# Will this change to a Trainium2 kernel pass its check?

The kernel runs 3 model parts in a row (fastc, vitl, phimoe) on the 8 cores of one Trainium2 chip. It is written with Tile and Bass and kept as a source tree under src/, which a build step joins into one file. The check builds it, runs it in the instruction-level simulator with the race detector on, and compares the outputs with a reference. The source before the change passes.

## The change

~~~diff
--- a/src/vitl/attn.py
+++ b/src/vitl/attn.py
@@ -1,6 +1,8 @@
 from src.common.attend import Shape, attend
 from src.common.base import BF, F32, P, Alu
-from src.common.exchange import scatter
+from src.common.exchange import Opened, scatter
+from src.common.rank0 import ARMS, route
+from src.common.base import CORES, POOL
 from src.common.project import down
 from src.vitl import config as C
 from src.vitl.plan import ATTN_OUT as OUT
@@ -17,9 +19,21 @@
         value=lambda h, i: v[:, i, 1 + 65 * h : 66 + 65 * h], row=None,
         values=lambda out: out[:, 1:129].rearrange("p (h e) -> p h e", h=2), sums=lambda out: out[:, 0:130:129], tiles=[q, k, v, mixed, env.bv], first=[],
     )
+    mine = keep.tile("v_mine", [P, 8, P], BF)
+    probe = keep.tile("v_probe", [1, 8, 16], BF)
+    opened = Opened(kit, [mine[:], probe[:]], 8)
     attend(kit, shape, zone, lambda j: [(mixed[:, j, :], slice(0, P))], env.bv[:])
-    mine = keep.tile("v_mine", [P, 8, P], BF)
-    scatter(kit, [(mine[:], "p R c", mixed[:], "p S c")])
+    scatter(kit, [(mine[:], "p R c", mixed[:], "p S c")], opened=opened)
+    cc = opened.cc
+    for arm in kit.tc.SwitchCoreId([POOL], n=ARMS):
+        rank = arm.logical % CORES
+        if rank:
+            way = route(arm.logical)
+            cc.remote_dma(probe[:, rank, :], mixed[0:1, 7, 0:16], remote_sem=cc.sems[rank], pid=way.peer_pid, routing_id=way.peer_routing_id, dma_engine_mask=way.peer_dma_mask)
+        else:
+            for r in (1, 2, 3, 4, 5, 6, 7):
+                cc.wait_inc(cc.sems[r], route(arm.logical + r).peer_dma_mask.bit_count(), acquire=[probe[:, r, :]], block_collective=True)
+    opened.close()
     meanwhile()
     env.stream.arrival(mine, mine[0:1, 0, 0:1])
     env.stream.cap = "vpast"
~~~

## Review

The diff replaces the scatter in src/vitl/attn.py with one that uses an Opened object made earlier, then adds extra remote transfers from seven ranks to rank 0. How does src/common/exchange.py define Opened and scatter, and what does close do?

~~~text
$ cat -n src/common/exchange.py | sed -n '1,80p'
1	from src.common.base import CORES
2	GROUP = [list(range(CORES))]
3	class Opened:
4	    def __init__(self, kit, buffers, sets=1, **options):
5	        self.context = kit.tc.collective(replica_groups=GROUP, sems=sets, shared_outs=buffers, **options)
6	        self.cc, self.left = self.context.__enter__(), sets
7	    def next(self):
8	        self.left -= 1
9	        return self.cc.sems[len(self.cc.sems) - self.left - 1]
10	    def close(self):
11	        self.context.__exit__(None, None, None)
12	def scatter(kit, *sets, opened=None):
13	    _run(kit, sets, "rearrange", opened)
14	def gather(kit, *sets, opened=None):
15	    _run(kit, sets, "repeat", opened)
16	def _run(kit, sets, form, opened):
17	    opened = opened or Opened(kit, [move[0] for moves in sets for move in moves], len(sets))
18	    cc = opened.cc
19	    for moves in sets:
20	        sem, total = opened.next(), 0
21	        for dst, dst_dims, src, src_dims, *sizes in moves:
22	            sizes = {"R": CORES, "S": CORES} | (sizes[0] if sizes else {})
23	            total += cc.remote_dma_broadcast_einops(dst, src, remote_sem=sem, sizes=sizes, **{form: f"R {src_dims} -> S {dst_dims}"})
24	        cc.wait_inc(sem, total, acquire=[move[0] for move in moves])
25	    if not opened.left:
26	        opened.close()
~~~

Opened enters kit.tc.collective with 8 sets, and scatter takes sems[0] and leaves 7, so it does not close; close is the exit of that context. The changed function is in src/vitl/attn.py and the diff shows part of it. What stands around the changed lines: where does mixed lie, and what follows the scatter?

~~~text
$ cat -n src/vitl/attn.py | sed -n '1,60p'
1	from src.common.attend import Shape, attend
2	from src.common.base import BF, F32, P, Alu
3	from src.common.exchange import scatter
4	from src.common.project import down
5	from src.vitl import config as C
6	from src.vitl.plan import ATTN_OUT as OUT
7	ORDER = [("fill", 0), ("neg", 0), ("pv", 0), ("fill", 1), ("put", 0), ("back", 0), ("put", 1)]
8	def attention(kit, env, y0, zone, keep, meanwhile):
9	    nc, q, k, v = kit.nc, env.q, env.k, env.v
10	    part = lambda h: slice(C.E * h, C.E * h + C.E)
11	    mixed = keep.tile("v_mixed", [P, 8, P], BF)
12	    halves = lambda lo, hi: [[(0, lo, hi), (1, lo, hi)]]
13	    shape = Shape(
14	        name="va", heads=[0, C.E], q_tiles=8, k_tiles=8, scale=0.125, order=ORDER, early=[], warm=0,
15	        fills=halves(0, 512) + halves(512, 1024), stacks=[[(0, range(4)), (1, range(4))], [(0, range(4, 8)), (1, range(4, 8))]],
16	        q=lambda h, j: q[part(h), j, :], raw=lambda h, j: q[part(h), j, :], keys=lambda h, lo, hi: k[part(h)].rearrange("p r c -> p (r c)")[:, lo:hi], k=lambda h, i: k[part(h), i, :],
17	        value=lambda h, i: v[:, i, 1 + 65 * h : 66 + 65 * h], row=None,
18	        values=lambda out: out[:, 1:129].rearrange("p (h e) -> p h e", h=2), sums=lambda out: out[:, 0:130:129], tiles=[q, k, v, mixed, env.bv], first=[],
19	    )
20	    attend(kit, shape, zone, lambda j: [(mixed[:, j, :], slice(0, P))], env.bv[:])
21	    mine = keep.tile("v_mine", [P, 8, P], BF)
22	    scatter(kit, [(mine[:], "p R c", mixed[:], "p S c")])
23	    meanwhile()
24	    env.stream.arrival(mine, mine[0:1, 0, 0:1])
25	    env.stream.cap = "vpast"
26	    env.stream.refill()
27	    x = keep.tile("v_x1", [P, C.D], F32)
28	    for s in range(2):
29	        w = env.stream.get(f"vo{s}")[:].rearrange("p (k n) -> p k n", k=8)
30	        y = kit.arena.bank(f"vo_y{s}", [P, 512], F32, OUT[s])
31	        down(kit, [([y[:]], None)], lambda c, _: mine[:, c, :], lambda c: w[:, c, :], 8, env.row_o[:, s * 512 : (s + 1) * 512])
32	        nc.vector.tensor_tensor(out=x[:, s * 512 : (s + 1) * 512], in0=y[:], in1=y0[:], op=Alu.add)
33	    env.stream.done("vo0", "vo1")
34	    env.stream.refill()
35	    return x
~~~

In attn.py keep holds mixed and mine, and meanwhile follows the scatter. So far keep and zone are printed only as arguments of attention. Where are keep and zone made in src/vitl?

~~~text
$ grep -rnE 'attention\(|keep|zone|TileContext\(|collective_sem|class Arena|\.SetAllocator|tile_pool|meanwhile' src/vitl
src/vitl/layer.py:22:def run(kit, env, y0, rest, publish, meanwhile, beside, keys):
src/vitl/layer.py:24:    keep = arena.right.restart()
src/vitl/layer.py:25:    qkv(kit, env, y0, arena.left.restart(), keep, rest)
src/vitl/layer.py:27:    env.stream.extra(keys, arena.keep.part(0, 8 * 1024))
src/vitl/layer.py:34:        meanwhile()
src/vitl/layer.py:35:    x = attention(kit, env, y0, arena.left.restart(), keep, at_exchange)
src/vitl/layer.py:40:    mlp(kit, env, arena.left, arena.keep, steps, Publisher(kit, full))
src/vitl/mlp.py:8:def start(kit, env, x, zone, send):
src/vitl/mlp.py:10:    env.h = normed(kit, zone, NORM, [lambda: x[:]], [[(ALL, ALL, ALL)]], P, C.KC, lambda c: cols("g_m", c), lambda c: cols("b_m", c), C.EPS, "vm", idle=((12, 7),))
src/vitl/mlp.py:11:    env.bias = zone.tile("vm_bias", [P, 32], F32)
src/vitl/mlp.py:15:    env.xb = zone.tile("vm_xb", [P, C.D], F32)
src/vitl/mlp.py:17:def mlp(kit, env, zone, keep, beside, publisher):
src/vitl/mlp.py:19:    y1 = keep.tile("y1", [P, C.D], BF, at=12 * 1024)
src/vitl/mlp.py:20:    hid = zone.tile("vm_hid", [P, 32, P], BF)
src/vitl/attn.py:8:def attention(kit, env, y0, zone, keep, meanwhile):
src/vitl/attn.py:11:    mixed = keep.tile("v_mixed", [P, 8, P], BF)
src/vitl/attn.py:20:    attend(kit, shape, zone, lambda j: [(mixed[:, j, :], slice(0, P))], env.bv[:])
src/vitl/attn.py:21:    mine = keep.tile("v_mine", [P, 8, P], BF)
src/vitl/attn.py:23:    meanwhile()
src/vitl/attn.py:27:    x = keep.tile("v_x1", [P, C.D], F32)
src/vitl/qkv.py:8:def hidden(kit, env, y0, zone):
src/vitl/qkv.py:10:    z = zone.tile("v_z", [P, 512], BF)
src/vitl/qkv.py:11:    diag = normalize(kit, zone, y0[:], z[:], C.EPS, "vn")
src/vitl/qkv.py:16:    h = zone.tile("v_h", [P, C.KC, P], BF)
src/vitl/qkv.py:20:def qkv(kit, env, y0, zone, keep, between):
src/vitl/qkv.py:22:    env.q, env.k, env.v = keep.tile("vq", [P, 8, P], BF), keep.tile("vk", [P, 8, P], BF), keep.tile("vv", [P, 8, SLOT], BF)
src/vitl/qkv.py:26:    h = hidden(kit, env, y0, zone)
src/vitl/qkv.py:29:        sends[n] = zone.tile("s_" + n, [P, 8, P], BF)
src/vitl/qkv.py:43:    send = zone.tile("s_v", [P, 8, P], BF)
~~~

The tiles vq, vk and vv that attention reads come from src/vitl/qkv.py. Where do its tiles lie?

~~~text
$ cat -n src/vitl/qkv.py | sed -n '1,70p'
1	from src.common.base import BF, F32, P, Act, Alu
2	from src.common.exchange import Opened, scatter
3	from src.common.norm import affine, normalize
4	from src.common.warm import warm
5	from src.vitl import config as C
6	from src.vitl.plan import QKV_NORM as NORM, QKV_QK as QK, QKV_V as V
7	SLOT = 2 * C.E + 4
8	def hidden(kit, env, y0, zone):
9	    nc, cols = kit.nc, env.cols
10	    z = zone.tile("v_z", [P, 512], BF)
11	    diag = normalize(kit, zone, y0[:], z[:], C.EPS, "vn")
12	    warm(kit, 12, 5, "vn")
13	    turned = kit.arena.bank("v_zt", [P, C.HALF, P], F32, NORM)
14	    for c in range(C.HALF):
15	        nc.tensor.matmul(turned[:, c, :], lhsT=z[:, c * P : (c + 1) * P], rhs=diag[:], start=True, stop=True)
16	    h = zone.tile("v_h", [P, C.KC, P], BF)
17	    for c in range(C.KC):
18	        affine(kit, nc.scalar if c < C.HALF else nc.vector, h[:, c, :], turned[:, c % C.HALF, :], cols("g_a", c), cols("b_a", c))
19	    return h
20	def qkv(kit, env, y0, zone, keep, between):
21	    nc, cols, stream, arena = kit.nc, env.cols, env.stream, kit.arena
22	    env.q, env.k, env.v = keep.tile("vq", [P, 8, P], BF), keep.tile("vk", [P, 8, P], BF), keep.tile("vv", [P, 8, SLOT], BF)
23	    nc.gpsimd.memset(env.v[:], 1.0)
24	    recv = env.v[:, :, 2 : 2 + 2 * C.E]
25	    opened = Opened(kit, [env.q[:], env.k[:], recv], 3)
26	    h = hidden(kit, env, y0, zone)
27	    sends, i = {}, 0
28	    for n in "qk":
29	        sends[n] = zone.tile("s_" + n, [P, 8, P], BF)
30	        for m in range(8):
31	            w = stream.get(f"v{n}{m // 4}")[:].rearrange("p (k n) -> p k n", k=8)
32	            out = arena.bank(f"{n}ps{m}", [P, P], F32, QK[i % 4])
33	            i += 1
34	            for c in range(C.KC):
35	                nc.tensor.matmul(out[:], lhsT=w[:, c, (m % 4) * P : (m % 4 + 1) * P], rhs=h[:, c, :], start=c == 0, stop=c == C.KC - 1)
36	            if m % 2:
37	                nc.vector.tensor_scalar(out=sends[n][:, m, :], in0=out[:], scalar1=cols("b_" + n, m), scalar2=None, op0=Alu.add)
38	            else:
39	                nc.scalar.activation(out=sends[n][:, m, :], in_=out[:], func=Act.Identity, bias=cols("b_" + n, m))
40	        stream.done(f"v{n}0", f"v{n}1")
41	        scatter(kit, [((env.q if n == "q" else env.k)[:], "p R c", sends[n][:], "p S c")], opened=opened)
42	    between()
43	    send = zone.tile("s_v", [P, 8, P], BF)
44	    for s in range(2):
45	        w = stream.get(f"vv{s}")[:].rearrange("p (k n) -> p k n", k=8)
46	        out = arena.bank(f"vps{s}", [P, 512], F32, V[s])
47	        for c in range(C.KC):
48	            nc.tensor.matmul(out[:], lhsT=h[:, c, :], rhs=w[:, c, :], start=c == 0, stop=c == C.KC - 1)
49	        nc.scalar.copy(out=send[:, 4 * s : 4 * s + 4, :], in_=out[:].rearrange("p (a b) -> p a b", b=P))
50	    stream.done("vv0", "vv1")
51	    scatter(kit, [(recv, "p R c", send[:], "p S c")], opened=opened)
~~~

layer.py line 35 runs attention with keep in the right arena and zone in the left, and calls a meanwhile from outside. Where does src define the arena and wire rest, publish, meanwhile and beside?

~~~text
$ grep -rnE 'collective_sem_count|TileContext|layer\.run|\brun\(|Last\(|\.opened|last\.|meanwhile|beside|class (Arena|Side|Zone)|def (restart|part|tile)\b' src
src/main.py:16:    run(tc, ins, outs)
src/vitl/layer.py:22:def run(kit, env, y0, rest, publish, meanwhile, beside, keys):
src/vitl/layer.py:34:        meanwhile()
src/vitl/layer.py:36:    send, steps = beside(x)
src/vitl/layer.py:45:        self.opened = meet(self.kit, [self.full[:, :, C.PIECES[piece]]], stream=f"y1{piece}")
src/vitl/layer.py:53:        collect(kit, [(lambda r: full[:, r, cols], full[:, :, cols], y1[:, cols])], then=store, engines=(POOL, SP), opened=self.opened)
src/vitl/mlp.py:17:def mlp(kit, env, zone, keep, beside, publisher):
src/vitl/mlp.py:45:        for step in beside.get(m, ()) if m < 32 else ():
src/vitl/mlp.py:67:        for step in beside[64]:
src/vitl/attn.py:8:def attention(kit, env, y0, zone, keep, meanwhile):
src/vitl/attn.py:23:    meanwhile()
src/schedule.py:16:def run(tc, ins, outs):
src/schedule.py:34:        y0, rest, publish = fastc.run(kit, env, settle, prepare, turn)
src/schedule.py:36:        vitl.run(kit, vit, y0, rest, publish, lambda: phimoe.turn_keys(kit, phi), lambda x: phimoe.beside_mlp(kit, phi, vit, x), keys)
src/common/arena.py:6:class Zone:
src/common/arena.py:9:    def tile(self, name, shape, dtype, at=None):
src/common/arena.py:19:    def restart(self, at=0):
src/common/arena.py:22:    def part(self, start, size):
src/common/arena.py:25:class Arena:
src/common/project.py:4:    def run(self, lo=0, hi=None):
src/common/project.py:13:        Product(kit, outs, part, lhs, rhs, chunks, bias).run()
src/phimoe/layer.py:47:def beside_mlp(kit, env, vit, x):
src/phimoe/layer.py:52:    last, norm, qkv = Last(kit, env, vit, big, small), Norm(kit, env, small), Qkv(kit, env, small)
src/phimoe/layer.py:54:    return last.send, {
src/phimoe/layer.py:55:        0: [lambda: last.keep(vit.xb)],
src/phimoe/layer.py:57:        5: [last.up],
src/phimoe/layer.py:58:        7: [last.down],
src/phimoe/layer.py:59:        13: [last.total],
src/phimoe/last.py:12:        self.opened = meet(kit, [self.normed[:]])
src/phimoe/last.py:17:        share(kit, 7, self.normed[:], mine[:], self.opened)
src/phimoe/last.py:22:        self.opened = Opened(kit, [self.parts[:]])
src/phimoe/last.py:51:        scatter(kit, [(self.parts[:], "p R c", part[:].rearrange("p a s k c -> p (a s) (k c)"), "p S c")], opened=self.opened)
src/fastc/layer.py:56:def run(kit, env, settle_others, prepare_others, turn_others):
src/fastc/layer.py:78:    def meanwhile():
src/fastc/layer.py:82:    x = attention(kit, env, x, arena.left.restart(), arena.right, before, meanwhile, opened)
src/fastc/attn.py:19:def attention(kit, env, tiles, zone, keep, before, meanwhile, opened):
src/fastc/attn.py:55:            meanwhile()
src/fastc/ffn.py:37:        y[0].run(0, 8)
src/fastc/ffn.py:39:        y[0].run(8)
src/fastc/ffn.py:40:        y[1].run()
(42 lines in all)
~~~

The grep showed src/phimoe/last.py lines 12 and 22 opening two collectives that are held across methods. What does each hold, and in which methods are they opened?

~~~text
$ cat -n src/phimoe/last.py | sed -n '1,60p'
1	from src.common.base import BF, F32, P, Act, Alu
2	from src.common.exchange import Opened, scatter
3	from src.common.rank0 import meet, share
4	from src.phimoe import config as C
5	from src.vitl.config import SLOPE
6	from src.phimoe.plan import LAST_UP as UP, LAST_DOWN as DOWN, LAST_TOTAL as TOTAL
7	KC = 8
8	class Last:
9	    def __init__(self, kit, env, vit, big, small):
10	        self.kit, self.env, self.vit, self.big, self.small = kit, env, vit, big, small
11	        self.normed = big.tile("l_normed", [P, KC, C.B], BF, at=0)
12	        self.opened = meet(kit, [self.normed[:]])
13	    def send(self, h):
14	        kit, nc = self.kit, self.kit.nc
15	        mine = self.small.tile("l_mine", [P, KC, C.B], BF)
16	        nc.vector.tensor_copy(mine[:], h[:, :, P - C.B :])
17	        share(kit, 7, self.normed[:], mine[:], self.opened)
18	        self.env.stream.arrival(self.normed, self.normed[0:1, 0, 0:1])
19	    def keep(self, x):
20	        kit, nc = self.kit, self.kit.nc
21	        self.parts = self.big.tile("l_parts", [P, 8, KC * C.MINE], BF, at=4096)
22	        self.opened = Opened(kit, [self.parts[:]])
23	        self.x = self.small.tile("l_x", [P, KC * P], BF)
24	        nc.vector.tensor_scalar(out=self.x[:], in0=x[:], scalar1=SLOPE, scalar2=None, op0=Alu.mult)
25	    def up(self):
26	        kit, nc = self.kit, self.kit.nc
27	        w = self.env.stream.get("vu0")[:].rearrange("p (k n) -> p k n", k=8)
28	        pre = kit.arena.bank("l_pre", [P, 4, C.B], F32, UP)
29	        for m in range(4):
30	            for c in range(KC):
31	                nc.tensor.matmul(pre[:, m, :], lhsT=w[:, c, m * P : (m + 1) * P], rhs=self.normed[:, c, :], start=c == 0, stop=c == KC - 1)
32	        self.hid = self.small.tile("l_hid", [P, 4, C.B], BF)
33	        self.env.stream.done("vu0")
34	        for m in range(4):
35	            nc.scalar.activation(out=self.hid[:, m, :], in_=pre[:, m, :], func=Act.Silu, scale=SLOPE, bias=self.vit.bias[:, m : m + 1])
36	    def down(self):
37	        kit, nc, env = self.kit, self.kit.nc, self.env
38	        halves = [env.stream.get(key)[:].rearrange("p (k n) -> p k n", k=8) for key in ("vl0", "vr0")]
39	        out = kit.arena.bank("l_down", [P, KC, C.B], F32, DOWN)
40	        for c in range(KC):
41	            cols = slice(c * P, (c + 1) * P)
42	            nc.tensor.matmul(out[:, c, :], lhsT=self.x[:, cols], rhs=env.only7[:], start=True, stop=False)
43	            for k in range(4):
44	                w = halves[c // 4][:, k, c % 4 * P : (c % 4 + 1) * P]
45	                nc.tensor.matmul(out[:, c, :], lhsT=w, rhs=self.hid[:, k, :], start=False, stop=k == 3)
46	        part = self.small.tile("l_part", [P, 4, 2, KC, C.MINE], BF)
47	        halves = out[:].rearrange("p k (s c) -> p s k c", s=2)
48	        nc.vector.tensor_scalar(out=part[:, 0, :, :, :], in0=halves, scalar1=1.0 / SLOPE, scalar2=None, op0=Alu.mult)
49	        flat = part[:].rearrange("p a s k c -> p a (s k c)")
50	        nc.vector.tensor_copy(flat[:, 1:4, :], flat[:, 0:1, :].to_broadcast([P, 3, 2 * KC * C.MINE]))
51	        scatter(kit, [(self.parts[:], "p R c", part[:].rearrange("p a s k c -> p (a s) (k c)"), "p S c")], opened=self.opened)
52	        env.stream.arrival(self.parts, self.parts[0:1, 0, 0:1])
53	        env.stream.cap = None
54	    def total(self):
55	        kit, nc = self.kit, self.kit.nc
56	        out = kit.arena.bank("l_total", [P, KC, C.MINE], F32, TOTAL)
57	        for r in range(8):
58	            nc.tensor.matmul(out[:], lhsT=kit.ident[:], rhs=self.parts[:, r, :], start=r == 0, stop=r == 7)
59	        nc.vector.tensor_copy(self.env.y1[:], out[:])
~~~

last.py opens its first collective when Last is made, in beside_mlp, and its second in keep, step 0 of the steps returned; both come after attention. How does src/common/arena.py place tiles, and what bounds and sharing does it allow?

~~~text
$ cat -n src/common/arena.py | sed -n '1,80p'
1	KB = 1024
2	SLOTS, SLOT_BYTES = 14, 8 * KB
3	PLAN = (("const", 12 * KB), ("rows", 11 * KB), ("ring", SLOTS * SLOT_BYTES), ("keep", 14 * KB), ("left", 19 * KB), ("right", 23 * KB))
4	BANK = 2 * KB
5	SIZE = {"dt.bfloat16": 2, "dt.float32": 4}
6	class Zone:
7	    def __init__(self, pool, name, start, size):
8	        self.pool, self.name, self.start, self.size, self.used, self.most = pool, name, start, size, 0, 0
9	    def tile(self, name, shape, dtype, at=None):
10	        width = SIZE[str(dtype)]
11	        for n in shape[1:]:
12	            width *= n
13	        at = self.used if at is None else at
14	        end = at + (width + 31) // 32 * 32
15	        assert end <= self.size, f"zone {self.name}: {name} ends at {end} of {self.size}"
16	        self.used = max(self.used, end)
17	        self.most = max(self.most, self.used)
18	        return self.pool.tile(list(shape), dtype, name=name, offset=self.start + at)
19	    def restart(self, at=0):
20	        self.used = at
21	        return self
22	    def part(self, start, size):
23	        assert start + size <= self.size
24	        return Zone(self.pool, f"{self.name}+{start}", self.start + start, size)
25	class Arena:
26	    def __init__(self, sbuf, psum):
27	        self.psum, self.zones, at = psum, {}, 0
28	        for name, size in PLAN:
29	            self.zones[name] = Zone(sbuf, name, at, size)
30	            at += size
31	    def __getattr__(self, name):
32	        return self.zones[name]
33	    def bank(self, name, shape, dtype, bank):
34	        return self.psum.tile(list(shape), dtype, name=name, offset=bank * BANK)
35	    def banks(self, name, shape, dtype, numbers):
36	        return [self.bank(f"{name}{i}", shape, dtype, n) for i, n in enumerate(numbers)]
~~~

schedule.py lines 34 to 36 run fastc then vitl. How are the kernel pieces and the arena set up?

~~~text
$ cat -n src/schedule.py | sed -n '1,60p'
1	from src.common.arena import Arena
2	from src.common.base import ACT, DVE, PE, POOL, Kit
3	from src.common.consts import constants
4	from src.common.stream import Stream
5	from src.fastc import layer as fastc
6	from src.fastc.weights import loads as fastc_loads
7	from src.phimoe import layer as phimoe
8	from src.phimoe.weights import loads as phimoe_loads
9	from src.vitl import layer as vitl
10	from src.vitl.weights import loads as vitl_loads
11	TAIL = "vu0 vu1 vl0 vr0 vu2 vu3 vl2 pq0 pq1 pkv vu4 vl4 vu5 vpast vu6 po0 vu7 vl6 po1 vr2 vr4 vr6"
12	def all_loads(kit):
13	    head, loads = vitl_loads(kit)
14	    loads |= phimoe_loads(kit)
15	    return fastc_loads(kit.ins) + head + [loads[key] for key in TAIL.split()], loads["kpast"]
16	def run(tc, ins, outs):
17	    with tc.sbuf_pool(name="sbuf", bufs=1) as sbuf, tc.psum_pool(name="psum", bufs=1) as psum, tc.manual_schedule(engines={PE, POOL, DVE, ACT}):
18	        arena = Arena(sbuf, psum)
19	        kit = Kit(tc, ins, outs, arena)
20	        loads, keys = all_loads(kit)
21	        stream = Stream(kit, loads)
22	        constants(kit)
23	        env = fastc.begin(kit, stream, arena.const, arena.right)
24	        stream.refill(upto="pw1")
25	        others = []
26	        def settle():
27	            others.extend((vitl.settle(kit, arena.const), phimoe.settle(kit, arena.const, arena.right)))
28	        def prepare():
29	            vitl.prepare(kit, others[0], stream, arena.const, arena.right)
30	            phimoe.prepare(kit, others[1], stream, arena.const, arena.right)
31	        def turn():
32	            others[0].cols.turn()
33	            others[1].cols.turn()
34	        y0, rest, publish = fastc.run(kit, env, settle, prepare, turn)
35	        vit, phi = others
36	        vitl.run(kit, vit, y0, rest, publish, lambda: phimoe.turn_keys(kit, phi), lambda x: phimoe.beside_mlp(kit, phi, vit, x), keys)
~~~

phimoe/layer.py line 47 holds beside_mlp, which constructs Last and so opens its collective after attention. Which tiles does it place in the zones, and does any name the right side near v_x1?

~~~text
$ cat -n src/phimoe/layer.py | sed -n '1,75p'
1	from src.common.base import BF, F32, P, Alu, Env
2	from src.common.consts import signed_swap
3	from src.phimoe import config as C
4	from src.phimoe.attn import Attention
5	from src.phimoe.finish import Finish
6	from src.phimoe.last import Last
7	from src.phimoe.norm import Norm
8	from src.phimoe.qkv import Qkv
9	from src.phimoe.weights import columns
10	from concourse import bass
11	def settle(kit, const, temp):
12	    nc, env = kit.nc, Env()
13	    env.swap = signed_swap(kit, const, 64, "swap64")
14	    own = temp.tile("p_own32", [64, C.MINE], F32)
15	    nc.vector.reduce_sum(out=own[:], in_=kit.ident[0:64, 0:64].rearrange("p (b g) -> p b g", g=C.G), axis=kit.X)
16	    env.own = const.tile("p_own", [64, C.MINE], BF)
17	    nc.vector.tensor_copy(env.own[:], own[:])
18	    return env
19	def prepare(kit, env, stream, const, temp):
20	    nc, ident = kit.nc, kit.ident
21	    env.stream = stream
22	    env.cols = columns(kit).load(const, temp, 6, nc.gpsimd)
23	    env.mean, env.ones32 = const.tile("p_mean", [P, P], BF), const.tile("p_ones16", [C.MINE, P], F32)
24	    nc.gpsimd.memset(env.mean[:], 1.0 / 1024)
25	    nc.gpsimd.memset(env.ones32[:], 1.0)
26	    env.ident32 = const.tile("p_ident16", [C.MINE, C.MINE], F32)
27	    nc.gpsimd.tensor_copy(env.ident32[:], ident[0 : C.MINE, 0 : C.MINE])
28	    flags, flag = temp.tile("p_flags", [P, 2, 8], F32), const.tile("p_flag", [P, 2], F32)
29	    nc.gpsimd.memset(flags[:], 0.0)
30	    nc.gpsimd.memset(flags[:, 0, 7:8], 1.0)
31	    nc.gpsimd.memset(flags[:, 1, 0:2], 1.0)
32	    nc.gpsimd.tensor_copy(flag[:], flags[:, :, bass.ds(kit.pid, 1)])
33	    env.only7, env.first2 = const.tile("p_only7", [P, C.B], BF), const.tile("p_first2", [P, P], BF)
34	    nc.gpsimd.tensor_scalar(out=env.only7[:], in0=ident[:, P - C.B :], scalar1=flag[:, 0:1], scalar2=None, op0=Alu.mult)
35	    nc.gpsimd.tensor_scalar(out=env.first2[:], in0=ident[:], scalar1=flag[:, 1:2], scalar2=None, op0=Alu.mult)
36	def turn_keys(kit, env):
37	    nc = kit.nc
38	    env.keys = kit.arena.rows.restart().tile("p_keys", [P, C.MINE, C.S + 1], BF)
39	    past = env.stream.get("kpast")[:].rearrange("p (n e) -> p n e", e=P)
40	    for i in range(C.MINE // 2):
41	        out = kit.arena.bank(f"kt{i}", [P, 2, C.S], F32, (2, 3, 4, 5, 0, 1)[i % 6])
42	        for k in range(2):
43	            for s in range(2):
44	                nc.tensor.matmul(out[:, k, s * P : (s + 1) * P], lhsT=past[:, 4 * i + 2 * k + s, :], rhs=kit.ident[:], start=True, stop=True)
45	        nc.vector.tensor_copy(env.keys[:, 2 * i : 2 * i + 2, 0 : C.S], out[:])
46	    env.stream.done("kpast")
47	def beside_mlp(kit, env, vit, x):
48	    arena = kit.arena
49	    low, big, small = arena.right.part(0, 10 * 1024), arena.right.part(14400, 8 * 1024), arena.keep.part(0, 12 * 1024)
50	    late = arena.right.part(10 * 1024, 4 * 1024)
51	    keys, env.y1 = env.keys, low.tile("l_y1", [P, 8, C.MINE], BF)
52	    last, norm, qkv = Last(kit, env, vit, big, small), Norm(kit, env, small), Qkv(kit, env, small)
53	    attn, end = Attention(kit, env, late, small), Finish(kit, env, big, small)
54	    return last.send, {
55	        0: [lambda: last.keep(vit.xb)],
56	        2: [attn.clear],
57	        5: [last.up],
58	        7: [last.down],
59	        13: [last.total],
60	        14: [norm.center],
61	        15: [norm.scale],
62	        16: [end.clear],
63	        17: [norm.apply],
64	        18: [lambda: qkv.project(norm.h, range(0, 3))],
65	        19: [lambda: qkv.project(norm.h, range(3, 5)), lambda: qkv.value(norm.h)],
66	        20: [lambda: qkv.rotate(keys, attn.diagonal())],
67	        21: [lambda: attn.scores(keys)],
68	        24: [attn.turn],
69	        25: [lambda: attn.mix(qkv.v)],
70	        28: [lambda: end.product(attn.mixed, range(0, 8))],
71	        29: [lambda: end.product(attn.mixed, range(8, 16)), end.send],
72	        64: [end.total],
73	    }
~~~

Arena sums in zone right are 2048+2048+2112+2048+2048=10304 for v_x1's start and 14400 for its end; v_probe adds 256, so it ends at 14656, while phimoe/layer.py line 49 starts big at 14400. Where does src/vitl/mlp.py read x after that?

~~~text
$ cat -n src/vitl/mlp.py | sed -n '1,40p'
1	from concourse import bass
2	from src.common.base import BF, F32, P, SP, Act, Alu
3	from src.common.norm import normed
4	from src.vitl import config as C
5	from src.vitl.plan import MLP_NORM as NORM, MLP_PRE as PRE, MLP_OUT as OUT
6	ALL = slice(0, P)
7	LAG = 2
8	def start(kit, env, x, zone, send):
9	    nc, cols = kit.nc, env.cols
10	    env.h = normed(kit, zone, NORM, [lambda: x[:]], [[(ALL, ALL, ALL)]], P, C.KC, lambda c: cols("g_m", c), lambda c: cols("b_m", c), C.EPS, "vm", idle=((12, 7),))
11	    env.bias = zone.tile("vm_bias", [P, 32], F32)
12	    twice = cols.tile[:, cols.at["b_up"] : cols.at["b_up"] + 64]
13	    nc.gpsimd.tensor_scalar(out=env.bias[:], in0=twice[:, bass.ds(kit.pid * 4, 32)], scalar1=C.SLOPE, scalar2=None, op0=Alu.mult)
14	    send(env.h)
15	    env.xb = zone.tile("vm_xb", [P, C.D], F32)
16	    nc.vector.tensor_tensor(out=env.xb[:], in0=x[:], in1=env.b_down[:], op=Alu.add)
17	def mlp(kit, env, zone, keep, beside, publisher):
18	    nc, stream, arena = kit.nc, env.stream, kit.arena
19	    y1 = keep.tile("y1", [P, C.D], BF, at=12 * 1024)
20	    hid = zone.tile("vm_hid", [P, 32, P], BF)
21	    ys = [arena.bank(f"vm_y{s}", [P, part.stop - part.start], F32, OUT[s]) for s, part in enumerate(C.PIECES)]
22	    def down(m, piece):
23	        part = C.PIECES[piece]
24	        side, first = ("l", 0) if piece == 0 else ("r", 512)
25	        w = stream.get(f"v{side}{m // 8 * 2}")[:].rearrange("p (k n) -> p k n", k=8)
26	        nc.tensor.matmul(ys[piece][:], lhsT=hid[:, m, :], rhs=w[:, m % 8, part.start - first : part.stop - first], start=m == 0, stop=m == 31)
27	    def finish(piece):
28	        part = C.PIECES[piece]
29	        nc.vector.scalar_tensor_tensor(out=y1[:, part], in0=ys[piece][:], scalar=1.0 / C.SLOPE, in1=env.xb[:, part], op0=Alu.mult, op1=Alu.add)
30	        publisher.store(y1, piece)
31	    for m in range(32 + LAG):
32	        if m < 32:
33	            up = stream.get(f"vu{m // 4}")[:].rearrange("p (k n) -> p k n", k=8)
34	            pre = arena.bank(f"vm_pre{m}", [P, P], F32, PRE[m % 2])
35	            for c in range(C.KC):
36	                nc.tensor.matmul(pre[:], lhsT=up[:, c, (m % 4) * P : (m % 4 + 1) * P], rhs=env.h[:, c, :], start=c == 0, stop=c == C.KC - 1)
37	            nc.scalar.activation(out=hid[:, m, :], in_=pre[:], func=Act.Silu, scale=C.SLOPE, bias=env.bias[:, m : m + 1])
38	        if m == 31:
39	            publisher.meet(0)
40	        if m >= LAG:
~~~

last.py line 11 puts l_normed at offset 0 of big, over the last 256 bytes of v_x1 as moved. What do the docs say of a new tile placed at an offset on which an older tile is still going to be read?

~~~text
$ grep -rnE 'offset=|overlap|released|after it was|stale' docs
(library or docs, not printed)
~~~

The docs grep named 02-tile.md line 48 on offsets. The sums rest on C.E and C.D of vitl and on C.B of phimoe, which the printed lines do not show. What values do the config files give?

~~~text
$ grep -rnE '^(E|D|B|KC|P|MINE|SIZE|HALF|CORES|B, |E, |D, )|\bE =|\bB =|\bB, | = 64' src
src/vitl/config.py:1:T, D, FF, HEADS, E = 1024, 1024, 4096, 16, 64
src/vitl/config.py:2:KC = D // 128
src/vitl/config.py:3:HALF = 4
src/vitl/config.py:4:EPS = 1e-5
src/vitl/config.py:5:PIECES = (slice(0, 512), slice(512, 768), slice(768, 1024))
src/common/norm.py:4:BANK = 512
src/common/base.py:5:BF, F32 = mybir.dt.bfloat16, mybir.dt.float32
src/common/base.py:6:P = 128
src/common/base.py:7:CORES = 8
src/common/base.py:8:EIGHT = ("core_a", "core_b", "hbm")
src/common/base.py:9:PE, ACT, DVE, POOL, SP = EngineType.PE, EngineType.Activation, EngineType.DVE, EngineType.Pool, EngineType.SP
src/common/arena.py:3:PLAN = (("const", 12 * KB), ("rows", 11 * KB), ("ring", SLOTS * SLOT_BYTES), ("keep", 14 * KB), ("left", 19 * KB), ("right", 23 * KB))
src/common/arena.py:4:BANK = 2 * KB
src/common/arena.py:5:SIZE = {"dt.bfloat16": 2, "dt.float32": 4}
src/common/attend.py:3:E = 64
src/phimoe/norm.py:4:KC, N = 8, C.MINE
src/phimoe/config.py:1:B, D, E, S, G = 32, 2048, 128, 256, 4
src/phimoe/config.py:2:KC = D // 128
src/phimoe/config.py:3:MINE = 16
src/phimoe/config.py:4:EPS = 1e-6
src/phimoe/last.py:7:KC = 8
src/phimoe/finish.py:36:        y2 = self.big.tile("p_y2", [C.B, C.D], BF, at=0)
src/phimoe/finish.py:38:            out = kit.arena.bank(f"p_y{n}", [C.B, 512], F32, Y[n])
src/fastc/config.py:2:KC = D // 128
src/fastc/config.py:3:EPS = 1e-5
src/fastc/layer.py:14:PARTS = [C.ALL, slice(P, C.WIN)]
src/fastc/attn.py:10:EDGE = 4
~~~

C.E is 64 and C.D is 1024 in vitl, C.B is 32 in phimoe, so l_normed spans 8*32*2=512 bytes from 14400, over the last 256 of v_x1. mlp.py line 16 reads all of x behind send on line 14. normed reads x through src/common/norm.py, which is called ahead of send. Through which operations and engines does it read x, and does it hold Pool work behind the meeting that Last opened?

~~~text
$ cat -n src/common/norm.py | sed -n '1,70p'
1	from src.common.base import BF, F32, Act, Alu
2	from src.common.warm import warm
3	CHUNK = 512
4	BANK = 512
5	def statistics(kit, zone, x, eps, name):
6	    nc = kit.nc
7	    n, d = x.shape
8	    parts = d // CHUNK
9	    stats = zone.tile(name + "_st", [n, parts * 6], F32)
10	    for c in range(parts):
11	        nc.vector.bn_stats(out=stats[:, c * 6 : c * 6 + 6], in_=x[:, c * CHUNK : (c + 1) * CHUNK])
12	    mv = zone.tile(name + "_mv", [n, 2], F32)
13	    nc.vector.bn_aggr(out=mv[:], in_=stats[:])
14	    rs = zone.tile(name + "_rs", [n, 1], F32)
15	    nc.vector.tensor_scalar(out=mv[:, 1:2], in0=mv[:, 1:2], scalar1=eps, scalar2=None, op0=Alu.add)
16	    nc.gpsimd.tensor_tensor(out=rs[:], in0=mv[:, 1:2], in1=kit.power[0:n, :], op=Alu.pow)
17	    return mv[:, 0:1], rs[:]
18	def normalize(kit, zone, x, c, eps, name, engine=None):
19	    nc = kit.nc
20	    n = x.shape[0]
21	    mean, rs = statistics(kit, zone, x, eps, name)
22	    other = zone.tile(name + "_nm", [n, 1], F32)
23	    if engine is nc.scalar:
24	        nc.vector.tensor_scalar(out=other[:], in0=mean, scalar1=-1.0, scalar2=None, op0=Alu.mult)
25	        nc.scalar.activation(out=c, in_=x, func=Act.Identity, bias=other[:])
26	    else:
27	        nc.vector.tensor_scalar(out=c, in0=x, scalar1=mean, scalar2=0.0, op0=Alu.subtract, op1=Alu.add, accum_out=other[:])
28	    diag = zone.tile(name + "_dg", [n, n], BF)
29	    nc.vector.tensor_scalar(out=diag[:], in0=kit.ident[0:n, 0:n], scalar1=rs, scalar2=None, op0=Alu.mult)
30	    return diag
31	def affine(kit, engine, out, in_, gain, bias, func=Act.Identity):
32	    if engine is kit.nc.scalar:
33	        engine.activation(out=out, in_=in_, func=func, scale=gain, bias=bias)
34	    else:
35	        engine.tensor_scalar(out=out, in0=in_, scalar1=gain, scalar2=bias, op0=Alu.mult, op1=Alu.add)
36	def normed(kit, zone, banks, tiles, picks, width, chunks, gain, bias, eps, name, func=Act.Identity, idle=(), hooks=(), works=(), last=None, empties=None):
37	    nc = kit.nc
38	    half = chunks // 2
39	    turned = [kit.arena.bank(f"{name}_t{i}", [128, half, width], F32, b) for i, b in enumerate(banks)]
40	    assert half * width <= BANK
41	    h = zone.tile(name + "_h", [128, chunks, width], BF)
42	    def empty(t, cols):
43	        for k in range(half):
44	            for i in range(2):
45	                c = i * half + k
46	                engine = nc.vector if i and func is Act.Identity else nc.scalar
47	                affine(kit, last if t and last and empties is None else engine, h[:, c, cols], turned[i][:, k, cols], gain(c), bias(c), func)
48	    for t, tile in enumerate(tiles):
49	        x = tile()
50	        z = zone.tile(f"{name}_z{t}", [x.shape[0], chunks * 128], BF)
51	        e = eps[t] if isinstance(eps, tuple) else eps
52	        diag = normalize(kit, zone, x, z[:], e, f"{name}{t}", nc.scalar if t and last is not nc.vector else None)
53	        if t < len(hooks):
54	            hooks[t]()
55	        if t < len(idle):
56	            warm(kit, *idle[t], f"{name}{t}")
57	        for c in range(chunks):
58	            for part, tokens, cols in picks[t]:
59	                nc.tensor.matmul(turned[c // half][:, c % half, cols], lhsT=z[part, c * 128 : (c + 1) * 128], rhs=diag[part, tokens], start=True, stop=True)
60	        empty(t, picks[t][0][2])
61	        if t < len(works):
62	            works[t](h)
63	    return h
~~~

02-tile.md line 48 gave the rule: the first write of a tile waits for the last use of tiles written earlier on its bytes. norm.py line 16 puts a Pool power in the reading of x. Does the check stop on the cycle around l_normed and v_x1?

## Verdict

1. The change opens the collective before attend, uses 8 slots instead of 1, adds seven probe sends to rank 0, and adds v_probe, 8*16*2=256 bytes, in zone right ahead of v_x1.
2. Slots: scatter takes sems[0] (exchange.py 7-9), probes take sems[1] to sems[7], one sender each; count and send use the same route mask. Weighed low.
3. Blocking wait: peers send behind their own broadcast and need nothing later from rank 0. Likely no cycle.
4. Memory before: 2048+2048+2112+2048+2048=10304, plus 4096 for v_x1 is 14400, where big starts (phimoe/layer.py 49). Now v_x1 covers 10560 to 14656. The zone of 23 KB (arena.py 3) holds it.
5. l_normed (last.py 11) covers 14400 to 14912, over 256 bytes of v_x1. Last.__init__ opens its collective at beside(x) (vitl/layer.py 36), before start, which takes the send it returns, reads x (mlp.py 8-16).
6. Its ready signal, likely the first write access of l_normed on Pool, waits for the last use of v_x1 (02-tile.md 48): mlp.py 16 on DVE. That stands behind the diag of norm.py 29, which needs the Pool power of norm.py 16, behind the signal under manual_schedule (schedule.py 17). Cycle: deadlock. This weighs most.

Forecast: deadlock.

## The check

~~~text
tile_stack_fastc_vitl_phimoe.py: 41 modules, 1733 lines
E   concourse.bass_interp.DeadlockException: Deadlock detected!
E   Tile w34_4272 (needed by I-5989, InstRemoteWaitInc from src/common/stream.py:30) is waiting for a slot of tag 'offset=72704 bytes=8192 bufs=1 align_bytes=32' of pool 'sbuf' (bufs=1); all of that tag's slots are held by w20_1850.
E   Tile w35_4350 (needed by I-5995, InstRemoteWaitInc from src/common/stream.py:30) is waiting for a slot of tag 'offset=80896 bytes=8192 bufs=1 align_bytes=32' of pool 'sbuf' (bufs=1); all of that tag's slots are held by w21_1855.
E   Tile w36_4382 (needed by I-6000, InstRemoteWaitInc from src/common/stream.py:30) is waiting for a slot of tag 'offset=89088 bytes=8192 bufs=1 align_bytes=32' of pool 'sbuf' (bufs=1); all of that tag's slots are held by w22_2119.
E   Tile w37_4387 (needed by I-6005, InstRemoteWaitInc from src/common/stream.py:30) is waiting for a slot of tag 'offset=97280 bytes=8192 bufs=1 align_bytes=32' of pool 'sbuf' (bufs=1); all of that tag's slots are held by w23_2125.
E   Tile w38_4415 (needed by I-6010, InstRemoteWaitInc from src/common/stream.py:30) is waiting for a slot of tag 'offset=105472 bytes=8192 bufs=1 align_bytes=32' of pool 'sbuf' (bufs=1); all of that tag's slots are held by w24_2131.
E   Tile w39_4502 (needed by I-6015, InstRemoteWaitInc from src/common/stream.py:30) is waiting for a slot of tag 'offset=113664 bytes=8192 bufs=1 align_bytes=32' of pool 'sbuf' (bufs=1); all of that tag's slots are held by w25_2136.
E   Tile w40_4541 (needed by I-6020, InstRemoteWaitInc from src/common/stream.py:30) is waiting for a slot of tag 'offset=121856 bytes=8192 bufs=1 align_bytes=32' of pool 'sbuf' (bufs=1); all of that tag's slots are held by w26_2410.
E   Tile w41_4671 (needed by I-6025, InstRemoteWaitInc from src/common/stream.py:30) is waiting for a slot of tag 'offset=130048 bytes=8192 bufs=1 align_bytes=32' of pool 'sbuf' (bufs=1); all of that tag's slots are held by w27_2416.
E   Tile l_normed_3742 (needed by I-3743, InstRemoteDMABroadcastHostgenTriggerAnt from src/common/exchange.py:6) is waiting for a slot of tag 'offset=186432 bytes=512 bufs=1 align_bytes=32' of pool 'sbuf' (bufs=1); live tiles on the bytes of that tag's free slots: v_x1_3707.
E   If the tiles on a line above must be live at the same time, raise bufs= for their tag or give some of them another tag.
E   If tiles on the same bytes must be live at the same time, give one of them other bytes, for example with offset= or a larger ring window.
Core 0 deadlocked waiting for tile slot w34_4272 (space=SB, bytes=1048576, tag=Some("offset=72704 bytes=8192 bufs=1 align_bytes=32_sbuf_95")) in I-5989
Core 0 deadlocked waiting for tile slot w35_4350 (space=SB, bytes=1048576, tag=Some("offset=80896 bytes=8192 bufs=1 align_bytes=32_sbuf_95")) in I-5995
Core 0 deadlocked waiting for tile slot w36_4382 (space=SB, bytes=1048576, tag=Some("offset=89088 bytes=8192 bufs=1 align_bytes=32_sbuf_95")) in I-6000
Core 0 deadlocked waiting for tile slot w37_4387 (space=SB, bytes=1048576, tag=Some("offset=97280 bytes=8192 bufs=1 align_bytes=32_sbuf_95")) in I-6005
Core 0 deadlocked waiting for tile slot w38_4415 (space=SB, bytes=1048576, tag=Some("offset=105472 bytes=8192 bufs=1 align_bytes=32_sbuf_95")) in I-6010
Core 0 deadlocked waiting for tile slot w39_4502 (space=SB, bytes=1048576, tag=Some("offset=113664 bytes=8192 bufs=1 align_bytes=32_sbuf_95")) in I-6015
Core 0 deadlocked waiting for tile slot w40_4541 (space=SB, bytes=1048576, tag=Some("offset=121856 bytes=8192 bufs=1 align_bytes=32_sbuf_95")) in I-6020
Core 0 deadlocked waiting for tile slot w41_4671 (space=SB, bytes=1048576, tag=Some("offset=130048 bytes=8192 bufs=1 align_bytes=32_sbuf_95")) in I-6025
Core 0 deadlocked waiting for tile slot l_normed_3742 (space=SB, bytes=65536, tag=Some("offset=186432 bytes=512 bufs=1 align_bytes=32_sbuf_95")) in I-3743
(cores stuck: [0]; every core's waits and its program are in check.log)
1 failed
~~~

## Finding the cause

The output names l_normed of 512 bytes waiting on v_x1, as the sums said; its waiting instruction is the ready signal's broadcast of exchange.py line 6. The free bytes of zone right above big start at 14400+8192=22592. Which tiles in src are placed in the right zone or at fixed offsets?

~~~text
$ grep -rnE 'arena\.right|right\.|at=|\.part\(|keep\.tile|restart\(' src
src/vitl/layer.py:24:    keep = arena.right.restart()
src/vitl/layer.py:25:    qkv(kit, env, y0, arena.left.restart(), keep, rest)
src/vitl/layer.py:27:    env.stream.extra(keys, arena.keep.part(0, 8 * 1024))
src/vitl/layer.py:32:        env.b_down = arena.rows.tile("v_b_down", [P, C.D], BF, at=8704)
src/vitl/layer.py:35:    x = attention(kit, env, y0, arena.left.restart(), keep, at_exchange)
src/vitl/layer.py:37:    start(kit, env, x, arena.left.restart(), send)
src/vitl/layer.py:39:    full = arena.ring.tile("y1_full", [P, 8, C.D], BF, at=8 * 1024)
src/vitl/mlp.py:19:    y1 = keep.tile("y1", [P, C.D], BF, at=12 * 1024)
src/vitl/attn.py:13:    mixed = keep.tile("v_mixed", [P, 8, P], BF)
src/vitl/attn.py:22:    mine = keep.tile("v_mine", [P, 8, P], BF)
src/vitl/attn.py:23:    probe = keep.tile("v_probe", [1, 8, 16], BF)
src/vitl/attn.py:41:    x = keep.tile("v_x1", [P, C.D], F32)
src/vitl/qkv.py:22:    env.q, env.k, env.v = keep.tile("vq", [P, 8, P], BF), keep.tile("vk", [P, 8, P], BF), keep.tile("vv", [P, 8, SLOT], BF)
src/schedule.py:23:        env = fastc.begin(kit, stream, arena.const, arena.right)
src/schedule.py:27:            others.extend((vitl.settle(kit, arena.const), phimoe.settle(kit, arena.const, arena.right)))
src/schedule.py:29:            vitl.prepare(kit, others[0], stream, arena.const, arena.right)
src/schedule.py:30:            phimoe.prepare(kit, others[1], stream, arena.const, arena.right)
src/common/arena.py:9:    def tile(self, name, shape, dtype, at=None):
src/common/arena.py:19:    def restart(self, at=0):
src/common/stream.py:53:    return zone.tile(f"w{name}", [P, SLOT], BF, at=at)
src/phimoe/layer.py:38:    env.keys = kit.arena.rows.restart().tile("p_keys", [P, C.MINE, C.S + 1], BF)
src/phimoe/layer.py:49:    low, big, small = arena.right.part(0, 10 * 1024), arena.right.part(14400, 8 * 1024), arena.keep.part(0, 12 * 1024)
src/phimoe/layer.py:50:    late = arena.right.part(10 * 1024, 4 * 1024)
src/phimoe/last.py:11:        self.normed = big.tile("l_normed", [P, KC, C.B], BF, at=0)
src/phimoe/last.py:21:        self.parts = self.big.tile("l_parts", [P, 8, KC * C.MINE], BF, at=4096)
src/phimoe/finish.py:10:        self.every = self.big.tile("p_every_o", [P, 8, C.KC * N], BF, at=4096)
src/phimoe/finish.py:25:        self.part = self.zone.restart().tile("p_part_o", [P, C.KC * N], BF)
src/phimoe/finish.py:36:        y2 = self.big.tile("p_y2", [C.B, C.D], BF, at=0)
src/fastc/layer.py:61:    hooks = (lambda: (env.first.turn(), prepare_qkv(kit, env, arena.const, arena.right)),)
src/fastc/layer.py:63:    behind = lambda: settle(kit, env, arena.const, arena.keep, arena.right)
src/fastc/layer.py:65:    qkv(kit, env, x, double, arena.left.restart())
src/fastc/layer.py:69:    opened = meet_mixed(kit, env, arena.right.restart())
src/fastc/layer.py:71:    env.diag = Diagonals(kit, arena.right, env.cols)
src/fastc/layer.py:82:    x = attention(kit, env, x, arena.left.restart(), arena.right, before, meanwhile, opened)
src/fastc/layer.py:83:    x = conv(kit, env, x, arena.left.restart(), arena.keep.restart())
src/fastc/layer.py:84:    x = ffn(kit, env, "f2", x, C.OWNED, C.OWN, OWN_PARTS, arena.right.restart(), arena.keep)
src/fastc/layer.py:86:    y0 = final(kit, env, 0, x[0](), arena.left.restart(), arena.keep)
src/fastc/final.py:15:    y = (keep if t else kit.arena.keep.part(13 * 1024, 1024)).tile(f"y0_{t}", [n, C.D], BF)
src/fastc/attn.py:13:    env.mixed_a, env.mixed_b = keep.tile("mixed_a", [C.E, 256 + 2 * EDGE], BF), keep.tile("mixed_b", [C.E, 1024 + 2 * EDGE], BF)
src/fastc/attn.py:14:    env.window, env.rest = keep.tile("window", [P, 4, P], BF), keep.tile("window_a", [P, 4, C.N1], BF)
(46 lines in all)
~~~

fastc/layer.py line 82 passes arena.right as keep to the earlier attention, and y0 comes out of fastc.run (schedule.py line 34). Where do y0 and the tiles of rest and publish lie?

~~~text
$ cat -n src/fastc/layer.py | sed -n '50,110p'
50	        fill_bias(env.rows[key], ins["fastc_" + name], nc.gpsimd)
51	    env.rows["g_out"], env.rows["b_out"] = (load_row(kit, temp, "row_" + n, ins["fastc_" + n], nc.gpsimd) for n in ("g_out", "b_out"))
52	def set_half_bias(kit, env):
53	    env.half_bias = kit.arena.const.tile("half_bias", [P, C.KC], F32)
54	    at = env.cols.at["b_pw1"] + C.KC
55	    kit.nc.vector.tensor_scalar(out=env.half_bias[:], in0=env.cols.tile[:, at : at + C.KC], scalar1=0.5, scalar2=None, op0=Alu.mult)
56	def run(kit, env, settle_others, prepare_others, turn_others):
57	    arena = kit.arena
58	    warm(kit, 11, 7, "start")
59	    load_table(kit, Act.Silu)
60	    env.cols = env.first
61	    hooks = (lambda: (env.first.turn(), prepare_qkv(kit, env, arena.const, arena.right)),)
62	    between = lambda: (env.rotation.spread(), zero_biases(kit, env, arena.const))
63	    behind = lambda: settle(kit, env, arena.const, arena.keep, arena.right)
64	    x, double = ffn(kit, env, "f1", env.x, C.WINDOW, C.WIN, PARTS, arena.left, arena.keep, hooks, between, behind, early=5)
65	    qkv(kit, env, x, double, arena.left.restart())
66	    env.stream.done("qk")
67	    env.stream.refill(upto="vk0")
68	    settle_others()
69	    opened = meet_mixed(kit, env, arena.right.restart())
70	    prepare(kit, env, arena.keep)
71	    env.diag = Diagonals(kit, arena.right, env.cols)
72	    env.diag.make(kit.nc.gpsimd, range(24))
73	    prepare_others()
74	    def before():
75	        load_table(kit, Act.Silu)
76	        turn_others()
77	        env.diag.make(kit.nc.gpsimd, range(24, C.TAPS * C.KC))
78	    def meanwhile():
79	        for n, bank in (("g_out", 2), ("b_out", 3)):
80	            setattr(env, n, arena.rows.tile("f" + n, [P, C.D], BF))
81	            spread_row(kit, getattr(env, n)[:], env.rows[n], bank, n)
82	    x = attention(kit, env, x, arena.left.restart(), arena.right, before, meanwhile, opened)
83	    x = conv(kit, env, x, arena.left.restart(), arena.keep.restart())
84	    x = ffn(kit, env, "f2", x, C.OWNED, C.OWN, OWN_PARTS, arena.right.restart(), arena.keep)
85	    env.stream.refill()
86	    y0 = final(kit, env, 0, x[0](), arena.left.restart(), arena.keep)
87	    rest = Late(C.TO_A.stop, lambda: final(kit, env, 1, x[1](), arena.keep, arena.keep))
88	    return y0, rest, lambda: publish(kit, y0, rest())
89	def publish(kit, b, a):
90	    nc = kit.nc
91	    full = nc.dram_tensor("y0_full", [C.T, C.D], BF)
92	    out = kit.outs[0]
93	    nc.gpsimd.dma_start(out=out[0:32, :], in_=a[C.A_ROWS, :])
94	    nc.gpsimd.dma_start(out=out[256 : 256 + P, :], in_=b[:])
95	    def store():
96	        for rows in (slice(32, 256), slice(256 + P, C.T)):
97	            nc.gpsimd.dma_start(out=out[rows, :], in_=full[rows, :])
98	    moves = [(lambda r: full[32 * r : 32 * r + 32, :], full[:, :], a[C.A_ROWS, :]), (lambda r: full[256 + P * r : 256 + P * r + P, :], full[:, :], b[:])]
99	    collect(kit, moves, then=store)
~~~

final.py line 15 puts y0 in zone keep; fastc's second ffn, f2, works in zone right, and rest is traced before vitl's attention. No printed placement in src names bytes of right above 22592 that are used after attention starts. Does the kernel pass with v_probe on 22592 to 22848 of right and v_x1 back at 10304?

The message names l_normed, 512 bytes, and v_x1 as a live tile on the bytes of its free slot. The diff's v_probe line in src/vitl/attn.py takes 8*16*2=256 bytes of zone right ahead of v_x1, so v_x1 runs from 10560 to 14656, past 14400, where src/phimoe/layer.py line 49 starts big and last.py line 11 puts l_normed. The ready signal from exchange.py line 6 needs l_normed, so it waits for the last use of v_x1, mlp.py line 16. That use stands on DVE behind norm.py line 29, which needs the Pool power of norm.py line 16; under manual_schedule that power stands behind the ready signal on Pool. Each waits for the other. The waits of the weight tiles w34 to w41 likely only follow from this stop.

~~~diff
--- a/src/vitl/attn.py
+++ b/src/vitl/attn.py
@@ -20,7 +20,7 @@
         values=lambda out: out[:, 1:129].rearrange("p (h e) -> p h e", h=2), sums=lambda out: out[:, 0:130:129], tiles=[q, k, v, mixed, env.bv], first=[],
     )
     mine = keep.tile("v_mine", [P, 8, P], BF)
-    probe = keep.tile("v_probe", [1, 8, 16], BF)
+    probe = keep.part(14400 + 8 * 1024, 256).tile("v_probe", [1, 8, 16], BF)
     opened = Opened(kit, [mine[:], probe[:]], 8)
     attend(kit, shape, zone, lambda j: [(mixed[:, j, :], slice(0, P))], env.bv[:])
     scatter(kit, [(mine[:], "p R c", mixed[:], "p S c")], opened=opened)
~~~

The build should get past l_normed, since v_x1 ends at 14400 again and v_probe lies on 22592 to 22848, above big and inside the 23552 bytes of the zone. The check likely passes; the early ready signal and the 8 slots are the remaining risk.

~~~text
tile_stack_fastc_vitl_phimoe.py: 41 modules, 1733 lines
Relative error of output 0 in the simulator: 4.304e-03
Relative error of output 1 in the simulator: 5.078e-03
Relative error of output 2 in the simulator: 6.583e-03
1 passed
~~~

## Why

In src/vitl/attn.py the change placed v_probe, 256 bytes, before v_x1 in zone right, so v_x1 ended at 14656, while l_normed starts at 14400. The build stopped with l_normed, needed by the broadcast from src/common/exchange.py line 6, waiting on the live v_x1. By the source, v_x1's last read (mlp.py line 16, DVE) follows norm.py line 29, which needs the Pool power of line 16, written behind that broadcast; the messages do not print this route. Moving only v_probe to 22592, with the early opening, 8 sets and probe sends kept, made the check pass, which bears out the placement as cause. In these runs the build stopped when v_x1 reached 256 bytes into l_normed, and the check passed with v_x1 ending where l_normed starts, as before the change.

Read before the verdict: src/common/exchange.py:1-80, src/vitl/attn.py:1-60, src/vitl/qkv.py:1-70, src/phimoe/last.py:1-60, src/common/arena.py:1-80, src/schedule.py:1-60, src/phimoe/layer.py:1-75, src/vitl/mlp.py:1-40, src/common/norm.py:1-70.
